# Will this change to a Trainium2 kernel pass its check?

The kernel runs 3 model parts in a row (tinystar, lstm, stablelm) on the 8 cores of one Trainium2 chip. It is written with Tile and Bass and kept as a source tree under src/, which a build step joins into one file. The check builds it, runs it in the instruction-level simulator with the race detector on, and compares the outputs with a reference. The source before the change passes.

## The change

~~~diff
--- a/src/late.py
+++ b/src/late.py
@@ -1,7 +1,7 @@
 from src.stablelm.layer import Attention
 from src.tinystar import handover
 LATE = """
-    d0 r0 d1 k2 w1  r1 p0 d2 k1  s r2 d3 b1 k1 b1  r3 o b4 d4 p2 b1  b4 r4 b4  b1 d5 b1 p3 b1  r5 d6 p4 y2-5
+    d0 r0 x1 d1 k2 w1  r1 x2 p0 d2 k1  s r2 d3 b1 k3 b1  r3 o b4 d4 p2 b1  b4 r4 b4  b1 d5 b1 p3 b1  r5 d6 p4 y2-5
     b4 r6 b5 d7 p5  r7 p6 v y5-7 c v b1 p7 b1
 """
 def late_layers(core, lstm, keys, angles, y0, outs):
@@ -12,6 +12,8 @@
             lstm.drive(int(value))
         elif kind == "r":
             lstm.step(int(value))
+        elif kind == "x":
+            lstm.receive(int(value))
         elif kind == "p":
             lstm.project(int(value))
         elif kind == "s":
--- a/src/lstm/layer.py
+++ b/src/lstm/layer.py
@@ -1,31 +1,36 @@
 from src.common.exchange import ToFirst, store_on_first
 from src.common.types import BF16, P
 from src.lstm.config import SEQS, STEPS
-from src.lstm.output import EARLY, order_inputs, own_inputs, project_rows, rows_on_first, share_rows, store_early_rows
+from src.lstm.output import EARLY, OwnInputs, project_rows, rows_on_first, share_rows, store_early_rows
 from src.lstm.state import turn_state
 from src.lstm.step import Gates, NextState
 class Lstm:
-    def __init__(self, core, loaded, xt):
-        self.core, self.xt = core, xt
+    def __init__(self, core, loaded, lstm_input):
+        self.core, self.input = core, lstm_input
         state, self.cell = turn_state(core, *loaded)
         self.states = {0: state}
         stream = core.stream
         self.w_in, self.w_back, self.w_o = stream.get("w_in"), stream.get("w_back"), stream.get("lstm_o")
-        self.x_mine, self.raws = own_inputs(core, xt)
+        self.own = OwnInputs(core, lstm_input)
+        self.own.load(0)
         self.rows = core.arena.tile("y1_mine", [SEQS, STEPS, P], BF16, name="y1_mine")
         self.gates, self.early, self.sent = {}, None, []
     def drive(self, t):
         self.gates[t] = Gates(self.core, t)
-        self.gates[t].drive(self.xt, self.w_in)
+        self.gates[t].drive(self.input, self.w_in)
     def step(self, t):
         following = NextState(self.core, t)
         self.gates[t].recur(self.states[t], self.w_back)
         self.cell, mine = self.gates[t].close(self.cell)
         self.states[t + 1] = following.share(mine)
     def project(self, t):
-        if t == 0:
-            order_inputs(self.core, self.x_mine, self.raws)
-        project_rows(self.core, t, self.x_mine, self.states[t + 1], self.w_o, self.rows[:, t, :])
+        part, place = self.input.part_of(t)
+        if place == 0:
+            self.own.order(part)
+        project_rows(self.core, t, self.own.tile, self.states[t + 1], self.w_o, self.rows[:, t, :])
+    def receive(self, part):
+        self.input.send(part)
+        self.own.load(part)
     def share(self):
         self.early = share_rows(self.core, self.rows[:, 0:EARLY, :], lambda: self.project(EARLY - 1))
     def open(self, first, stop):
--- a/src/lstm/output.py
+++ b/src/lstm/output.py
@@ -3,20 +3,20 @@
 from src.common.types import BF16, F32, P
 from src.lstm.config import KT, SEQS, STEPS
 EARLY = 2
-def own_inputs(core, xt):
-    mine = core.arena.tile("x_mine", [P, STEPS, SEQS], BF16, name="x_mine")
-    at, first, raws = 0, 0, []
-    for part in xt:
-        n = part.shape[-1] // 12
-        raw = core.arena.tile("x_raw", [P, 8, 12 * n], BF16, at=at, name=f"x_raw{first}")
-        core.nc.sync.dma_start(out=raw[:], in_=part[:, :, bass.ds(core.pid % 6, 1), :].squeeze(2))
-        raws.append((raw, first, n))
-        at, first = at + 192 * n, first + n
-    return mine, raws
-def order_inputs(core, mine, raws):
-    for raw, first, n in raws:
-        out = mine[:, first : first + n, :].rearrange("p t (c j) -> p t c j", c=8)
-        core.nc.vector.tensor_copy(out, raw[:].rearrange("p c (t j) -> p t c j", j=12))
+class OwnInputs:
+    def __init__(self, core, lstm_input):
+        self.core, self.input, self.raw = core, lstm_input, {}
+        self.tile = core.arena.tile("x_mine", [P, STEPS, SEQS], BF16, name="x_mine")
+    def load(self, part):
+        tile = self.input.tiles[part]
+        raw = self.core.arena.tile("x_raw", [P, 8, tile.shape[-1]], BF16, name=f"x_raw{part}")
+        self.core.nc.sync.dma_start(out=raw[:], in_=tile[:, :, bass.ds(self.core.pid % 6, 1), :].squeeze(2))
+        self.raw[part] = raw
+    def order(self, part):
+        raw = self.raw[part]
+        first = sum(t.shape[-1] for t in self.input.tiles[:part]) // 12
+        out = self.tile[:, first : first + raw.shape[-1] // 12, :].rearrange("p t (c j) -> p t c j", c=8)
+        self.core.nc.vector.tensor_copy(out, raw[:].rearrange("p c (t j) -> p t c j", j=12))
 def project_rows(core, t, x_mine, state, w_o, out):
     nc = core.nc
     bank = core.arena.bank("rows", [SEQS, P], F32, name=f"y1_{t}_bank")
--- a/src/lstm/step.py
+++ b/src/lstm/step.py
@@ -2,9 +2,6 @@
 from src.common.types import ACT, ALU, BF16, F32, P
 from src.lstm.config import KT, SEQS
 I, F, G, O = range(4)
-def inputs(xt, t, k):
-    part, t = (xt[0], t) if t < 2 else (xt[1], t - 2)
-    return part[:, :, k % 6, 12 * t : 12 * (t + 1)]
 class Gates:
     def __init__(self, core, t):
         self.core, self.t = core, t
@@ -14,13 +11,13 @@
         return self.banks[gate // 2][:, gate % 2, :]
     def matmul(self, gate, lhsT, rhs, start=False, stop=False):
         self.core.nc.tensor.matmul(self.part(gate), lhsT, rhs, start=start, stop=stop, skip_group_check=True)
-    def drive(self, xt, w_in):
+    def drive(self, lstm_input, w_in):
         core = self.core
         ones = core.consts.ones[0:1, 0:SEQS]
         for gate in range(4):
             self.matmul(gate, core.rows_late.at("gates", P * gate, P), ones, start=gate % 2 == 0)
             for k in range(KT):
-                self.matmul(gate, w_in[:, k, gate, :], inputs(xt, self.t, k))
+                self.matmul(gate, w_in[:, k, gate, :], lstm_input.at(self.t, k))
     def recur(self, state, w_back):
         for gate in range(4):
             for k in range(KT):
--- a/src/schedule.py
+++ b/src/schedule.py
@@ -33,12 +33,12 @@
             core.rows_late = Rows(core, "rows_late", rows, core.nc.gpsimd)
             late.extend([lstm_state.load_state(core, ins), stablelm_weights.load_angles(core, ins)])
         keys = Keys(core, "turn_keys")
-        x, (xt, handover_exchange) = tinystar.run(core, x, load_rest, keys)
+        x, lstm_input = tinystar.run(core, x, load_rest, keys)
         loaded, angles = late
         y0 = handover.round_output(core, x)
-        handover.send_input(core, y0, handover_exchange)
+        lstm_input.send_first(y0)
         keys.role = "late"
         core.nc.scalar.preload_act_table(ACT.Exp)
-        keys.turn_groups(4)
-        late_layers(core, Lstm(core, loaded, xt), keys, angles, y0, outs)
+        keys.turn_groups(2)
+        late_layers(core, Lstm(core, loaded, lstm_input), keys, angles, y0, outs)
 
--- a/src/tinystar/handover.py
+++ b/src/tinystar/handover.py
@@ -1,31 +1,44 @@
 from src.common.exchange import Gather, ToFirst, store_on_first
 from src.common.types import BF16, P
 from src.tinystar.config import KT, TOKENS, WIDTH
-FIRST = 32
-SOON = 24
+FIRST, STEP = 32, 12
+PARTS = ((0, 2), (2, 5), (5, 8))
 def round_output(core, x):
     y0 = core.arena.tile("y0", [P, WIDTH], BF16, name="y0")
     core.nc.vector.tensor_copy(y0[:], x[:])
     return y0
-CUTS = ((FIRST, FIRST + SOON), (FIRST + SOON, TOKENS))
-def open_handover(core):
-    tiles, at = [], 0
-    for i, (lo, hi) in enumerate(CUTS):
-        tiles.append(core.arena.tile("xt", [P, 8, KT, hi - lo], BF16, at=at, name=f"xt{i}"))
-        at += 16 * KT * (hi - lo)
-    return tiles, Gather(core, [t[:].rearrange("p r k m -> p r (k m)") for t in tiles])
-def send_input(core, y0, exchange):
-    arena, eye, parts, at = core.arena, core.consts.eye, [], 0
-    bank = arena.bank("narrow", [P, KT, TOKENS], BF16, turn=0, name="y0t_bank")
-    for k in range(KT):
-        core.nc.tensor.transpose(bank[:, k, :], y0[:, k * P : (k + 1) * P], eye[:])
-    for i, (lo, hi) in enumerate(CUTS):
-        packed = arena.tile("y0t", [P, KT, hi - lo], BF16, at=at, name=f"y0t{i}")
-        core.nc.vector.tensor_copy(packed[:], bank[:, :, lo:hi])
-        parts.append(packed[:].rearrange("p k m -> p (k m)"))
-        at += 2 * KT * (hi - lo)
-    marks = exchange.send(parts, "R p f -> S p R f")
-    core.stream.open("xt", marks[1])
+class Input:
+    def __init__(self, core):
+        self.core, self.tiles, self.packed, at = core, [], [], 0
+        for first, stop in PARTS:
+            n = STEP * (stop - first)
+            self.tiles.append(core.arena.tile("xt", [P, 8, KT, n], BF16, at=at, name=f"xt{first}"))
+            at += 16 * KT * n
+        self.exchange = self.gather(0)
+    def gather(self, part):
+        return Gather(self.core, [self.tiles[part][:].rearrange("p r k m -> p r (k m)")])
+    def send_first(self, y0):
+        arena, eye, at = self.core.arena, self.core.consts.eye, 0
+        bank = arena.bank("narrow", [P, KT, TOKENS], BF16, turn=0, name="y0t_bank")
+        for k in range(KT):
+            self.core.nc.tensor.transpose(bank[:, k, :], y0[:, k * P : (k + 1) * P], eye[:])
+        for first, stop in PARTS:
+            lo, hi = FIRST + STEP * first, FIRST + STEP * stop
+            packed = arena.tile("y0t", [P, KT, hi - lo], BF16, at=at, name=f"y0t{first}")
+            self.core.nc.vector.tensor_copy(packed[:], bank[:, :, lo:hi])
+            self.packed.append(packed)
+            at += 512
+            if first == 0:
+                self.core.stream.open("xt", self.send(0, self.exchange))
+    def send(self, part, exchange=None):
+        exchange = exchange or self.gather(part)
+        (mark,) = exchange.send([self.packed[part][:].rearrange("p k m -> p (k m)")], "R p f -> S p R f")
+        return mark
+    def part_of(self, t):
+        return next((i, t - first) for i, (first, stop) in enumerate(PARTS) if t < stop)
+    def at(self, t, k):
+        part, place = self.part_of(t)
+        return self.tiles[part][:, :, k % KT, STEP * place : STEP * (place + 1)]
 def send_output(core, y0):
     rows = core.nc.dram_tensor("y0_first", [8 * P, WIDTH], BF16)
     slots = rows[:, :].rearrange("(m c) d -> c m d", c=8)
--- a/src/tinystar/layer.py
+++ b/src/tinystar/layer.py
@@ -3,7 +3,7 @@
 from src.common.exchange import Gather
 from src.tinystar.attend import Attention
 from src.tinystar.config import HEAD, HEADS, LAYERS, TOKENS, WIDTH
-from src.tinystar.handover import open_handover
+from src.tinystar.handover import Input
 from src.tinystar.project import keys_and_values, normed, queries
 from src.tinystar.ffn import feed_forward
 from src.tinystar.output import attention_output
@@ -48,7 +48,7 @@
         mix = attention.run()
         attention_output(core, i, x, mix)
         if i == LAYERS - 1:
-            handover = open_handover(core)
+            lstm_input = Input(core)
         if i:
             keys.turn_groups(1, "SS")
         h = normed(core, x, i, "g_m", "b_m", f"m{i}")
@@ -56,5 +56,5 @@
         if i == 0:
             core.stable_gains.turn("total")
         keys.turn_groups(1 + i, "SS")
-    return x, handover
+    return x, lstm_input
 
~~~

## Review

The change splits the LSTM input handover into three exchanges and reorders late work. Which files exist under src?

~~~text
$ wc -l src/*
    1 src/NAME
  206 src/build.py
   24 src/common/arena.py
   47 src/common/consts.py
   24 src/common/core.py
   50 src/common/exchange.py
    7 src/common/matmul.py
   14 src/common/norm.py
    7 src/common/order.py
   21 src/common/pipe.py
   36 src/common/plan.py
    2 src/common/ring.py
   58 src/common/stream.py
   21 src/common/transpose.py
    9 src/common/types.py
   33 src/common/vectors.py
   37 src/late.py
   21 src/loads.py
    4 src/lstm/config.py
   43 src/lstm/layer.py
   43 src/lstm/output.py
   10 src/lstm/plan.py
   27 src/lstm/state.py
   54 src/lstm/step.py
   18 src/lstm/weights.py
   19 src/main.py
   43 src/schedule.py
   42 src/stablelm/cache.py
   12 src/stablelm/config.py
   51 src/stablelm/layer.py
   36 src/stablelm/mix.py
   32 src/stablelm/output.py
   40 src/stablelm/plan.py
   80 src/stablelm/project.py
   22 src/stablelm/scores.py
   48 src/stablelm/softmax.py
   23 src/stablelm/weights.py
  113 src/tinystar/attend.py
   14 src/tinystar/config.py
   55 src/tinystar/ffn.py
   35 src/tinystar/handover.py
   59 src/tinystar/layer.py
   12 src/tinystar/output.py
   24 src/tinystar/plan.py
   46 src/tinystar/project.py
   26 src/tinystar/weights.py
 1649 total
~~~

The listing named src/stablelm/plan.py with 40 lines. Which sizes, GAP tables and SHARED owners does it give?

~~~text
$ cat -n src/stablelm/plan.py | sed -n '1,40p'
1	FIXED = [("stable_gains_rows", 2048)]
2	WORK = [
3	    ("y0", 1536),
4	    ("values", 8192),
5	    ("sx", 2048),
6	    ("query_blocks", 2048),
7	    ("v_new", 512),
8	    ("scores", 2048),
9	    ("top", 256),
10	    ("spread_max", 512),
11	]
12	SHARED = {"x_raw": "query_blocks", "y2_mine": "v_new", "smix": "spread_max"}
13	WEIGHTS = {"sk": 0, "sv": 8192, "so": 55296, "sq": 63488}
14	GAP, GAP_BYTES = 16384, 20480
15	EARLY = [
16	    ("sxn", 2048),
17	    ("sh", 4096),
18	    ("qk", 2048),
19	    ("turning", 1024),
20	    ("product", 1024),
21	    ("sq", 512),
22	    ("angles_cast", 64),
23	]
24	LATE = [
25	    ("shifted", 2048),
26	    ("weight_blocks", 4096),
27	    ("new_diagonal", 1024),
28	    ("srec", 2048),
29	    ("smix_half", 2048),
30	    ("sx_mine", 512),
31	    ("smix_all", 4096),
32	    ("y2", 4096),
33	]
34	BANKS = {"late": (5, 1, 2), "qkv": (5, 2, 1), "odd": (7, 1, 1)}
35	def values_spot(group):
36	    if group < 2:
37	        return "values", 4096 * group
38	    if group < 4:
39	        return "ring", WEIGHTS["sq"] + 4096 * (group - 2)
40	    return ("ring", 4096 * (group - 4)) if group < 8 else ("keys", 4096 * (group - 8))
~~~

The change calls core.stream.open for xt after the first send alone, and turns 2 key groups rather than 4. What do open, get and the ring do in src/common/stream.py?

~~~text
$ cat -n src/common/stream.py | sed -n '1,58p'
1	from src.common.order import SYNC
2	from src.common.ring import SLOT, SLOTS
3	from src.common.types import BF16
4	SEMAPHORES = 12
5	IN_FLIGHT = 4
6	RUN = 1536
7	class Load:
8	    def __init__(self, name, shape, parts, spot=None, at=0, run=RUN):
9	        self.name, self.shape, self.parts, self.spot, self.at, self.run = name, shape, parts, spot, at, run
10	class Gate:
11	    def __init__(self, name):
12	        self.name = name
13	class Stream:
14	    def __init__(self, core, items):
15	        self.core, self.items, self.next, self.slot, self.count = core, list(items), 0, 0, 0
16	        self.landed = [core.tc.alloc_semaphore(f"landed{i}") for i in range(SEMAPHORES)]
17	        self.tiles, self.marks, self.gate, self.sections = {}, {}, None, []
18	    def open(self, name, mark):
19	        self.marks[name] = mark
20	    def start(self, name):
21	        while name not in self.tiles:
22	            self._step()
23	    def run_ahead(self, count):
24	        for _ in range(count):
25	            if self.next == len(self.items) or (isinstance(self.items[self.next], Gate) and self.items[self.next].name not in self.marks):
26	                return
27	            self._step()
28	    def get(self, name, ahead=4):
29	        self.start(name)
30	        self.run_ahead(ahead)
31	        return self.tiles[name]
32	    def _step(self):
33	        item, core = self.items[self.next], self.core
34	        self.next += 1
35	        if isinstance(item, Gate):
36	            self.gate = self.marks[item.name]
37	            return
38	        if item.spot is None:
39	            spot, at = "ring", self.slot % SLOTS * SLOT
40	            self.slot += 1
41	        else:
42	            spot, at = item.spot, item.at
43	        tile = core.arena.tile(spot, item.shape, BF16, at=at, name=f"w_{item.name}")
44	        landed = self.landed[self.count % SEMAPHORES]
45	        self.count += 1
46	        done = {(landed, 16 * len(item.parts)): [tile[:]]}
47	        with core.tc.tile_critical(name=f"load_{item.name}", done=done) as section:
48	            for pick, source in item.parts:
49	                core.nc.sync.dma_start(out=pick(tile), in_=source, max_dma_last_dim=item.run).then_inc(landed, 16)
50	        if self.gate is not None:
51	            core.tc.add_manual_dep(section, self.gate.ins.name, SYNC, reason="bulk loads wait for the exchange")
52	        self.sections.append(section)
53	        if len(self.sections) > IN_FLIGHT:
54	            earlier = self.sections[-1 - IN_FLIGHT].name
55	            core.tc.add_manual_dep(section, earlier, SYNC, reason="an exchange queues behind all loads in flight")
56	        self.tiles[item.name] = tile
57	def whole(tile):
58	    return tile[:]
~~~

The change replaces keys.turn_groups(4) by keys.turn_groups(2) in src/schedule.py. What is the surrounding order there, and what are loads and late?

~~~text
$ cat -n src/schedule.py | sed -n '1,43p'
1	from contextlib import ExitStack
2	from src.common.core import Core
3	from src.common.types import ACT
4	from src.common.stream import Stream
5	from src.common.vectors import Columns, Rows
6	from src.loads import bulk
7	from src.late import late_layers
8	from src.lstm.layer import Lstm
9	from src.lstm import state as lstm_state
10	from src.lstm import weights as lstm_weights
11	from src.stablelm import weights as stablelm_weights
12	from src.stablelm.cache import Keys
13	from src.tinystar import handover
14	from src.tinystar import layer as tinystar
15	from src.tinystar import weights as tinystar_weights
16	def run(tc, ins, outs):
17	    with ExitStack() as stack:
18	        core = Core(stack, tc)
19	        stack.enter_context(tc.manual_schedule())
20	        x = tinystar.load_tokens(core, ins)
21	        core.stream = Stream(core, bulk(core, ins))
22	        core.stream.start("q0")
23	        core.load_consts()
24	        core.consts.load("eye")
25	        core.gains = Columns(core, "gains", 6, tinystar_weights.column_vectors(ins), core.nc.scalar)
26	        core.consts.cast("eye")
27	        core.rows = Rows(core, "rows", tinystar_weights.row_vectors(ins), core.nc.scalar)
28	        core.consts.load("step", "spread", "split")
29	        late = []
30	        def load_rest():
31	            core.stable_gains = Columns(core, "stable_gains", 8, stablelm_weights.column_vectors(ins), core.nc.gpsimd)
32	            rows = lstm_weights.row_vectors(ins, core.pid) + stablelm_weights.row_vectors(ins)
33	            core.rows_late = Rows(core, "rows_late", rows, core.nc.gpsimd)
34	            late.extend([lstm_state.load_state(core, ins), stablelm_weights.load_angles(core, ins)])
35	        keys = Keys(core, "turn_keys")
36	        x, (xt, handover_exchange) = tinystar.run(core, x, load_rest, keys)
37	        loaded, angles = late
38	        y0 = handover.round_output(core, x)
39	        handover.send_input(core, y0, handover_exchange)
40	        keys.role = "late"
41	        core.nc.scalar.preload_act_table(ACT.Exp)
42	        keys.turn_groups(4)
43	        late_layers(core, Lstm(core, loaded, xt), keys, angles, y0, outs)
~~~

Hazard: x_raw0 to x_raw2 share query_blocks. Where does src/loads.py put its gates and the value loads?

~~~text
$ cat -n src/loads.py | sed -n '1,21p'
1	from src.common.stream import Gate
2	from src.lstm import weights as lstm
3	from src.stablelm import cache
4	from src.stablelm import weights as stablelm
5	from src.tinystar import weights as tinystar
6	def bulk(core, ins):
7	    keys = [cache.key_load(ins, g) for g in range(16)]
8	    values = [cache.value_load(ins, g) for g in range(16)]
9	    w_in, w_back, lstm_o = lstm.loads(ins, core.pid)
10	    sq, sk, sv, so = stablelm.loads(ins)
11	    kv0, q0, o0, up0, down0 = tinystar.loads(ins, 0)
12	    kv1, q1, o1, up1, down1 = tinystar.loads(ins, 1)
13	    return [
14	        kv0, q0,
15	        Gate("kv0"), o0, *up0, *down0[:2], kv1, *down0[2:], keys[0], q1, keys[1], o1, keys[2],
16	        Gate("kv1"), up1[0], *keys[3:5], up1[1], *keys[5:7], *up1[2:], keys[7], *down1[:2], keys[8], *down1[2:], keys[9],
17	        w_in, w_back, lstm_o, *keys[10:14],
18	        Gate("state0"), *keys[14:],
19	        Gate("rows"), sq, sk, sv, *values[0:2],
20	        Gate("state3"), *values[2:], so,
21	    ]
~~~

The old own_inputs placed its two raws at different offsets, the new OwnInputs.load gives no at. What do lines of src/lstm/output.py say about those offsets and about project_rows and share_rows?

~~~text
$ cat -n src/lstm/output.py | sed -n '1,43p'
1	from concourse import bass
2	from src.common.exchange import Gather
3	from src.common.types import BF16, F32, P
4	from src.lstm.config import KT, SEQS, STEPS
5	EARLY = 2
6	def own_inputs(core, xt):
7	    mine = core.arena.tile("x_mine", [P, STEPS, SEQS], BF16, name="x_mine")
8	    at, first, raws = 0, 0, []
9	    for part in xt:
10	        n = part.shape[-1] // 12
11	        raw = core.arena.tile("x_raw", [P, 8, 12 * n], BF16, at=at, name=f"x_raw{first}")
12	        core.nc.sync.dma_start(out=raw[:], in_=part[:, :, bass.ds(core.pid % 6, 1), :].squeeze(2))
13	        raws.append((raw, first, n))
14	        at, first = at + 192 * n, first + n
15	    return mine, raws
16	def order_inputs(core, mine, raws):
17	    for raw, first, n in raws:
18	        out = mine[:, first : first + n, :].rearrange("p t (c j) -> p t c j", c=8)
19	        core.nc.vector.tensor_copy(out, raw[:].rearrange("p c (t j) -> p t c j", j=12))
20	def project_rows(core, t, x_mine, state, w_o, out):
21	    nc = core.nc
22	    bank = core.arena.bank("rows", [SEQS, P], F32, name=f"y1_{t}_bank")
23	    nc.tensor.matmul(bank[:], x_mine[:, t, :], core.consts.eye[:], start=True, stop=False)
24	    nc.tensor.matmul(bank[:], core.consts.ones[0:1, 0:SEQS], core.rows_late.at("lstm_b_o", 0, P), start=False, stop=False)
25	    for k in range(KT):
26	        nc.tensor.matmul(bank[:], state[:, k, :], w_o[:, k, :], start=False, stop=k == KT - 1)
27	    nc.vector.tensor_copy(out, bank[:])
28	def share_rows(core, mine, fill):
29	    rows = core.arena.tile("y1", [SEQS, 8, EARLY, P], BF16, name="y1_early")
30	    exchange = Gather(core, [rows[:].rearrange("s r t u -> s r (t u)")], "rows")
31	    fill()
32	    flat = mine.rearrange("s t u -> s (t u)")
33	    (mark,) = exchange.send([flat], "R (c j) f -> S (j c) R f", sizes={"c": 8})
34	    core.stream.open("rows", mark)
35	    return rows
36	def store_early_rows(core, rows, out):
37	    for t in range(EARLY):
38	        step = out[SEQS * t : SEQS * (t + 1), :].rearrange("s (r u) -> s r u", u=P)
39	        core.nc.sync.dma_start(out=step, in_=rows[:, :, t, :])
40	def rows_on_first(core, first, stop):
41	    rows = core.nc.dram_tensor(f"y1_from{first}", [SEQS * (stop - first), 8 * P], BF16)
42	    slots = rows[:, :].rearrange("(t j c) (r u) -> r c j t u", j=12, c=8, u=P)
43	    return rows, (rows[:, :], lambda rank: slots[rank])
~~~

The overlap verdict depends on how Tile treats a new tile laid over an earlier one with later readers. Which lines of the docs speak of overlapping, release or stale tiles?

~~~text
$ grep -rnE '(overlap|stale|released|after release|use.after)' docs
(library or docs, not printed)
~~~

loads.py line 19 puts values0 and values1 behind the rows gate, opened in share_rows; no gate names xt. The grep pointed to docs/trainium-docs/programming-models/02-tile.md, lines 36 to 71. What does a tile do that lies over one with later readers?

~~~text
$ cat -n docs/trainium-docs/programming-models/02-tile.md | sed -n '30,75p'
(library or docs, not printed)
~~~

Tile docs, on tiles placed with an offset: the first write of such a tile waits for the last use of tiles written earlier on its bytes. Open: when query_blocks is written and which loads and key counts the b steps need. How does stablelm/layer.py order them?

~~~text
$ cat -n src/stablelm/layer.py | sed -n '1,51p'
1	from src.common.types import BF16, P
2	from src.stablelm import mix as mixing
3	from src.stablelm import project, softmax
4	from src.stablelm.config import MINE
5	from src.stablelm.scores import scores
6	from src.stablelm.output import MixExchange, output, own_rows, store_output
7	from src.stablelm.weights import cast_angles
8	class Attention:
9	    def __init__(self, core, keys, angles, rows, open_last):
10	        self.core, self.rows = core, None
11	        self.pieces = task(self, core, keys, angles, rows, open_last)
12	    def emit(self, n=1):
13	        for _ in range(n):
14	            next(self.pieces)
15	    def store(self, out):
16	        store_output(self.core, self.rows, out)
17	def task(layer, core, keys, angles, rows, open_last):
18	    arena, nc = core.arena, core.nc
19	    angles = cast_angles(core, angles)
20	    x = project.take_rows(core, rows)
21	    xn = project.normed(core, x)
22	    yield
23	    h = project.turned(core, xn)
24	    yield
25	    bank = yield from project.queries_keys_values(core, h)
26	    qk = project.rotated(core, bank, angles)
27	    v_new = arena.tile("v_new", [P, MINE], BF16, name="v_new")
28	    nc.vector.tensor_copy(v_new[:], bank[:, 2, :])
29	    new = project.new_scores(core, qk)
30	    yield
31	    queries = project.turned_queries(core, qk)
32	    own = own_rows(core, x)
33	    yield
34	    s = yield from scores(core, keys, queries)
35	    weights = softmax.cleared_weights(core)
36	    top = softmax.tops(core, s)
37	    yield
38	    negative, wide = softmax.maxima(core, top, new)
39	    yield
40	    spread = softmax.spread_maxima(core, wide)
41	    softmax.cache_weights(core, s, spread, weights)
42	    diagonal = softmax.new_weights(core, new, negative)
43	    yield
44	    exchange = MixExchange(core)
45	    mix = yield from mixing.mixed(core, weights, diagonal, v_new, exchange.open)
46	    every = exchange.send(mix)
47	    yield
48	    layer.rows, send = output(core, own, every, open_last)
49	    yield
50	    send()
51	    yield
~~~

The kernel runs in manual_schedule, src/schedule.py line 19. Which docs say whether instructions keep program order on each engine?

~~~text
$ grep -rnE manual_schedule docs/trainium-docs/programming-models
(library or docs, not printed)
~~~

x_raw is placed at query_blocks, which the attention writes; layer.py line 31 calls project.turned_queries. Which engine writes query_blocks in turned_queries in src/stablelm/project.py, and how many yields of queries_keys_values come before it?

~~~text
$ cat -n src/stablelm/project.py | sed -n '22,80p'
22	    for a in range(2):
23	        for k in range(BLOCKS // 2):
24	            for j in (k, k + 4):
25	                source, out = banks[j // 4][:, j % 4, :], h[:, a, j, :]
26	                gain, bias = core.stable_gains.at("g", a, j), core.stable_gains.at("b", a, j)
27	                if j < 4 or (j == 4 and a == 0):
28	                    nc.vector.tensor_scalar(out, source, gain, bias, ALU.mult, ALU.add)
29	                else:
30	                    nc.scalar.activation(out, source, ACT.Identity, bias=bias, scale=gain)
31	    return h
32	def queries_keys_values(core, h):
33	    bank = core.arena.bank("qkv", [P, 3, MINE], F32, name="sqkv_bank")
34	    ones = core.consts.ones[0:1, 0:SEQS]
35	    for i, name in enumerate(("q", "k", "v")):
36	        w = core.stream.get(f"s{name}")
37	        order = [(a, k) for a in range(2) for k in (0, 4, 1, 5, 2, 6, 3, 7)]
38	        pairs = [(h[:, a, k, :], w[:, BLOCKS * a + k, :]) for a, k in order]
39	        accumulate(core.nc, bank[:, i, :], pairs + [(ones, core.rows_late.at(f"s_b_{name}", 0, MINE))])
40	        yield
41	    return bank
42	def rotated(core, bank, angles):
43	    arena, nc = core.arena, core.nc
44	    qk = arena.tile("qk", [P, 2 * HEADS, HEAD], F32, name="qk")
45	    source = bank[:, 0:2, :].rearrange("b i (h e) -> b (i h) e", e=HEAD)
46	    nc.scalar.copy(qk[:, :, 2 * ROTARY :], source[:, :, 2 * ROTARY :])
47	    shape = [P, 2 * HEADS, ROTARY]
48	    cos, sin = (angles[:, i, :].unsqueeze(1).to_broadcast(shape) for i in range(2))
49	    lo, hi = source[:, :, 0:ROTARY], source[:, :, ROTARY : 2 * ROTARY]
50	    part = lambda i: arena.tile("turning", shape, F32, at=256 * i, name=f"turning{i}")
51	    a, b, c, d = (part(i) for i in range(4))
52	    nc.vector.tensor_tensor(a[:], lo, cos, ALU.mult)
53	    nc.vector.tensor_tensor(b[:], hi, sin, ALU.mult)
54	    nc.vector.tensor_tensor(c[:], hi, cos, ALU.mult)
55	    nc.vector.tensor_tensor(d[:], lo, sin, ALU.mult)
56	    nc.vector.tensor_tensor(qk[:, :, 0:ROTARY], a[:], b[:], ALU.subtract)
57	    nc.vector.tensor_tensor(qk[:, :, ROTARY : 2 * ROTARY], c[:], d[:], ALU.add)
58	    return qk
59	def new_scores(core, qk):
60	    arena, nc = core.arena, core.nc
61	    product = arena.tile("product", [P, HEADS, HEAD], F32, name="product")
62	    nc.vector.tensor_tensor(product[:], qk[:, 0:HEADS, :], qk[:, HEADS:, :], ALU.mult)
63	    out = arena.tile("small", [P, HEADS], F32, at=384, name="new_scores")
64	    nc.vector.tensor_reduce(out[:], product[:], X, ALU.add)
65	    return out
66	def turned_queries(core, qk):
67	    arena, nc = core.arena, core.nc
68	    out = arena.tile("query_blocks", [P, 2, 2, 2, SEQS], BF16, name="query_blocks")
69	    nc.gpsimd.memset(out[:], 0.0)
70	    q = arena.tile("sq", [P, MINE], BF16, name="sq")
71	    nc.vector.tensor_copy(q[:].rearrange("b (h e) -> b h e", e=HEAD), qk[:, 0:HEADS, :])
72	    bank = arena.bank("odd", [P, 2, SEQS], BF16, name="sq_bank")
73	    for i in range(2):
74	        nc.tensor.transpose(bank[:, i, :], q[:, i * P : (i + 1) * P], core.consts.eye[:])
75	    for half in range(2):
76	        for par in range(2):
77	            target = out[half * HEAD : (half + 1) * HEAD, half, :, par, :]
78	            source = bank[par * HEAD : (par + 1) * HEAD, :, :]
79	            (nc.vector.tensor_copy if par else nc.scalar.copy)(target, source)
80	    return out
~~~

The docs grep pointed to 02-tile.md line 184, where a manual region is described. Does a manual region keep program order on each engine with slot waits still added, so that a wait on a later instruction of the same engine cannot be met?

~~~text
$ cat -n docs/trainium-docs/programming-models/02-tile.md | sed -n '180,215p'
(library or docs, not printed)
~~~

In this region the order per engine is fixed, a slot wait that only a later instruction of the same engine could end stops the build, and query_blocks is cleared by gpsimd in turned_queries. What remains is the slot order of x_raw and query_blocks: can any engine order meet those waits?

## Verdict

1. The change cuts the input into three exchanges, sends parts 1 and 2 at x1 and x2, and orders raw part i only at p0, p2 and p5.
2. Before, the raws had separate offsets (output.py 11, 14) and order_inputs read both at p0, before the attention wrote query_blocks, which shares their bytes (stablelm/plan.py 12).
3. Now no x_raw is given an at, so all lie at one offset. Tile makes a first write wait for the last use of earlier tiles there, and manual_schedule (schedule.py 19) fixes each engine's order. x_raw1's sync load waits for the p0 copy. x_raw2's sync load at x2 waits for the p2 vector copy. The sq load stands behind the rows gate (loads.py 19), opened in s after x2, so behind that load on sync. The b4 before p2 needs sq (project.py 36), and rotated's vector operations (52-57) precede the p2 copy: a cycle.
4. A second cycle: the gpsimd memset of query_blocks (69) waits for the p5 copy of x_raw2, while the vector copy at line 79, written before p5, needs the memset.
5. Keys: 4+2+1+1 equals 2+2+1+3, and scores (layer.py 34) come after k3; closed. Semaphore counts of the new exchanges were not worked through; open, but the build likely stops first with a deadlock.

Forecast: deadlock.

## The check

~~~text
tile_stack_tinystar_lstm_stablelm.py: 44 modules, 1505 lines
E   concourse.bass_interp.DeadlockException: Deadlock detected!
E   Tile x_raw2_2360 (needed by I-2361, InstDMACopy from src/lstm/output.py:13) is waiting for a slot of tag 'offset=187072 bytes=576 bufs=1 align_bytes=32' of pool 'arena' (bufs=1); all of that tag's slots are held by x_raw1_2210.
E   If the tiles on a line above must be live at the same time, raise bufs= for their tag or give some of them another tag.
E   If tiles on the same bytes must be live at the same time, give one of them other bytes, for example with offset= or a larger ring window.
Core 0 deadlocked waiting for tile slot x_raw2_2360 (space=SB, bytes=73728, tag=Some("offset=187072 bytes=576 bufs=1 align_bytes=32_arena_95")) in I-2361
(cores stuck: [0]; every core's waits and its program are in check.log)
1 failed
~~~

## Finding the cause

Forecast deadlock held: x_raw2 waits for the slot of x_raw1. A place of its own for the raws would end the sharing with query_blocks too. Bytes past the stablelm table lie under the tinystar spots rows and wkv: where are those tiles placed and last read?

~~~text
$ grep -rnE '("wkv"|"rows"|wkv|core\.rows\b)' src
src/tinystar/output.py:11:        accumulate(nc, bank[:], pairs + [(core.consts.ones[0:1, 0:TOKENS], core.rows.at("b_o", WIDTH * i + lo, hi - lo))])
src/tinystar/project.py:25:    nc.tensor.matmul(bank[:, 0:HEAD], ones, core.rows.at("b_k", HEAD * i, HEAD), start=False, stop=False)
src/tinystar/project.py:26:    nc.tensor.matmul(bank[:, HEAD : 2 * HEAD], ones, core.rows.at("b_v", HEAD * i, HEAD), start=False, stop=True)
src/tinystar/project.py:40:            pairs.append((core.rows.at("b_q", WIDTH * i + hp * P, P), ones))
src/tinystar/plan.py:13:    ("rows", 9728),
src/tinystar/plan.py:14:    ("wkv", 1536),
src/tinystar/weights.py:12:    ], spot="wkv")
src/tinystar/ffn.py:30:    ones, bias = core.consts.ones[0:1, 0:TOKENS], core.rows.at("b_down", WIDTH * i + lo, hi - lo)
src/tinystar/ffn.py:52:        body.finished("tensor", h, hid, core.consts.ones, core.rows.tile, *[core.consts.eye][:groups])
src/schedule.py:27:        core.rows = Rows(core, "rows", tinystar_weights.row_vectors(ins), core.nc.scalar)
src/lstm/output.py:22:    bank = core.arena.bank("rows", [SEQS, P], F32, name=f"y1_{t}_bank")
src/lstm/output.py:30:    exchange = Gather(core, [rows[:].rearrange("s r t u -> s r (t u)")], "rows")
src/lstm/output.py:34:    core.stream.open("rows", mark)
src/lstm/state.py:26:    core.warm(8, "rows")
src/lstm/plan.py:10:BANKS = {"gates": (0, 1, 4), "rows": (4, 1, 1)}
src/loads.py:19:        Gate("rows"), sq, sk, sv, *values[0:2],
src/stablelm/output.py:15:        self.exchange = Gather(self.core, [self.every[:].rearrange("p r i b -> p r (i b)")], "rows")
~~~

The message names I-2361 at src/lstm/output.py line 13. Which held-back instructions does check.log list around it?

~~~text
$ grep -rnE '(x_raw|order|InstDMACopy|w_sq|query_blocks|sqkv_bank)' check.log
3:Core 0, ins I-5639, InstRemoteWaitInc from src/common/stream.py:47 deadlocked waiting for instruction I-2361, InstDMACopy from src/lstm/output.py:13 to start in instruction I-5639
776:Core 0, ins I-3187, InstMemset from src/stablelm/project.py:69 deadlocked waiting for instruction I-2361, InstDMACopy from src/lstm/output.py:13 to start in instruction I-3187
804:Core 0, ins I-3198, InstDMACopy from src/stablelm/output.py:8 deadlocked waiting for instruction I-5707, InstRemoteWaitInc from src/common/stream.py:47 to start in instruction I-3198
12312:Core 0, ins I-5709, InstRemoteWaitInc from src/common/stream.py:47 deadlocked waiting for instruction I-3198, InstDMACopy from src/stablelm/output.py:8 to start in instruction I-5709
23543:Core 0, ins I-4423, InstTensorCopy from src/lstm/output.py:19 deadlocked waiting for instruction I-2361, InstDMACopy from src/lstm/output.py:13 to complete in instruction I-4423
23795:Core 0, ins I-4506, InstDMACopy from src/common/exchange.py:50 deadlocked waiting for instruction I-3875, InstRemoteWaitInc from src/common/exchange.py:47 to complete in instruction I-4506
23796:Core 0, ins I-4506, InstDMACopy from src/common/exchange.py:50 deadlocked waiting for instruction I-3828, InstRemoteWaitInc from src/common/exchange.py:47 to complete in instruction I-4506
23797:Core 0, ins I-4506, InstDMACopy from src/common/exchange.py:50 deadlocked waiting for instruction I-3773, InstRemoteWaitInc from src/common/exchange.py:47 to complete in instruction I-4506
23798:Core 0, ins I-4506, InstDMACopy from src/common/exchange.py:50 deadlocked waiting for instruction I-3935, InstRemoteWaitInc from src/common/exchange.py:47 to complete in instruction I-4506
23799:Core 0, ins I-4506, InstDMACopy from src/common/exchange.py:50 deadlocked waiting for instruction I-3998, InstRemoteWaitInc from src/common/exchange.py:47 to complete in instruction I-4506
23800:Core 0, ins I-4506, InstDMACopy from src/common/exchange.py:50 deadlocked waiting for instruction I-3888, InstRemoteWaitInc from src/common/exchange.py:47 to complete in instruction I-4506
23801:Core 0, ins I-4506, InstDMACopy from src/common/exchange.py:50 deadlocked waiting for instruction I-3726, InstRemoteDMABroadcastHostgenTriggerAnt from src/common/exchange.py:36 to complete in instruction I-4506
23802:Core 0, ins I-4506, InstDMACopy from src/common/exchange.py:50 deadlocked waiting for instruction I-3833, InstRemoteWaitInc from src/common/exchange.py:47 to complete in instruction I-4506
23803:Core 0, ins I-4506, InstDMACopy from src/common/exchange.py:50 deadlocked waiting for instruction I-3786, InstRemoteWaitInc from src/common/exchange.py:47 to complete in instruction I-4506
23804:Core 0, ins I-4506, InstDMACopy from src/common/exchange.py:50 deadlocked waiting for instruction I-3739, InstRemoteWaitInc from src/common/exchange.py:47 to complete in instruction I-4506
[cut]
~~~

What do lines 1 to 25 of src/lstm/output.py hold after the change?

~~~text
$ cat -n src/lstm/output.py | sed -n '1,25p'
1	from concourse import bass
2	from src.common.exchange import Gather
3	from src.common.types import BF16, F32, P
4	from src.lstm.config import KT, SEQS, STEPS
5	EARLY = 2
6	class OwnInputs:
7	    def __init__(self, core, lstm_input):
8	        self.core, self.input, self.raw = core, lstm_input, {}
9	        self.tile = core.arena.tile("x_mine", [P, STEPS, SEQS], BF16, name="x_mine")
10	    def load(self, part):
11	        tile = self.input.tiles[part]
12	        raw = self.core.arena.tile("x_raw", [P, 8, tile.shape[-1]], BF16, name=f"x_raw{part}")
13	        self.core.nc.sync.dma_start(out=raw[:], in_=tile[:, :, bass.ds(self.core.pid % 6, 1), :].squeeze(2))
14	        self.raw[part] = raw
15	    def order(self, part):
16	        raw = self.raw[part]
17	        first = sum(t.shape[-1] for t in self.input.tiles[:part]) // 12
18	        out = self.tile[:, first : first + raw.shape[-1] // 12, :].rearrange("p t (c j) -> p t c j", c=8)
19	        self.core.nc.vector.tensor_copy(out, raw[:].rearrange("p c (t j) -> p t c j", j=12))
20	def project_rows(core, t, x_mine, state, w_o, out):
21	    nc = core.nc
22	    bank = core.arena.bank("rows", [SEQS, P], F32, name=f"y1_{t}_bank")
23	    nc.tensor.matmul(bank[:], x_mine[:, t, :], core.consts.eye[:], start=True, stop=False)
24	    nc.tensor.matmul(bank[:], core.consts.ones[0:1, 0:SEQS], core.rows_late.at("lstm_b_o", 0, P), start=False, stop=False)
25	    for k in range(KT):
~~~

The log showed line 776, the query_blocks memset, waiting for I-2361 to start, and the text showed x_raw1 holding the slot; rows and wkv are used in tinystar files, by their grep. Does the kernel build and pass once the three raws have 1536 bytes of their own at the end of the stablelm table?

The message names x_raw2, needed by I-2361 at src/lstm/output.py line 13, waiting for bytes held by x_raw1. OwnInputs.load gives no at, so each raw starts at the first byte of query_blocks. At x2 the sync load of x_raw2 waits for the last read of x_raw1, the vector copy at p2. The attention written before p2 needs sq, whose load stands behind the rows gate, opened in s after x2, and so behind x_raw2 on sync; rotated's vector operations precede the p2 copy, which closes the cycle. The query_blocks memset would likewise wait for the p5 copy of x_raw2. The change set it off by dropping at in load and moving order from p0 to p0, p2 and p5. The patch gives the raws separate bytes outside query_blocks.

~~~diff
--- a/src/lstm/output.py
+++ b/src/lstm/output.py
@@ -9,7 +9,8 @@
         self.tile = core.arena.tile("x_mine", [P, STEPS, SEQS], BF16, name="x_mine")
     def load(self, part):
         tile = self.input.tiles[part]
-        raw = self.core.arena.tile("x_raw", [P, 8, tile.shape[-1]], BF16, name=f"x_raw{part}")
+        at = 16 * sum(t.shape[-1] for t in self.input.tiles[:part])
+        raw = self.core.arena.tile("x_raw", [P, 8, tile.shape[-1]], BF16, at=at, name=f"x_raw{part}")
         self.core.nc.sync.dma_start(out=raw[:], in_=tile[:, :, bass.ds(self.core.pid % 6, 1), :].squeeze(2))
         self.raw[part] = raw
     def order(self, part):
--- a/src/stablelm/plan.py
+++ b/src/stablelm/plan.py
@@ -8,8 +8,9 @@
     ("scores", 2048),
     ("top", 256),
     ("spread_max", 512),
+    ("x_raw", 1536),
 ]
-SHARED = {"x_raw": "query_blocks", "y2_mine": "v_new", "smix": "spread_max"}
+SHARED = {"y2_mine": "v_new", "smix": "spread_max"}
 WEIGHTS = {"sk": 0, "sv": 8192, "so": 55296, "sq": 63488}
 GAP, GAP_BYTES = 16384, 20480
 EARLY = [
~~~

The kernel likely builds and passes: the raws lie at 0, 384 and 960 of a 1536-byte spot, apart from query_blocks, and the tinystar tiles beneath have ended. The likeliest remaining fault is a semaphore race from the additional exchanges, whose counts were not worked through.

~~~text
tile_stack_tinystar_lstm_stablelm.py: 44 modules, 1507 lines
Relative error of output 0 in the simulator: 4.516e-03
Relative error of output 1 in the simulator: 4.788e-03
Relative error of output 2 in the simulator: 5.884e-03
1 passed
~~~

The fix was run again with one part left out at a time (lines of the changed kernel):
- src/lstm/output.py:12: needed; without it: E   concourse.bass_interp.DeadlockException: Deadlock detected!
- src/stablelm/plan.py:11: needed; without it: E   KeyError: 'x_raw'
- src/stablelm/plan.py:12: needed; without it: E   concourse.bass_interp.DeadlockException: Deadlock detected!

## Why

The build stopped in Tile's scheduler: x_raw2, loaded on sync at x2, waited for the slot held by x_raw1, which the vector copy at p2 reads. By the source, that copy follows vector work that needs sq, and the load of sq follows x_raw2's on sync. The printed log shows a stream.py:47 instruction waiting for I-2361 to start, but not which load it belongs to. With offsets and a spot of their own, the raws passed. Restoring only the shared offset, or only the query_blocks spot, deadlocked again; the latter fits the memset waiting for the p5 copy.

Here the build deadlocked where raws copied at p0, p2 and p5 shared an offset or lay on query_blocks, and passed where they had their own bytes or, at separate offsets, were all copied at p0.

Read before the verdict: src/stablelm/plan.py:1-40, src/common/stream.py:1-58, src/schedule.py:1-43, src/loads.py:1-21, src/lstm/output.py:1-43, docs/trainium-docs/programming-models/02-tile.md:30-75, src/stablelm/layer.py:1-51, src/stablelm/project.py:22-80, docs/trainium-docs/programming-models/02-tile.md:180-215.
